# Will this change to a Trainium2 kernel pass its check?

The kernel runs 3 model parts in a row (vith, minicpm2, bitnet) on the 8 cores of one Trainium2 chip. It is written with Tile and Bass and kept as a source tree under src/, which a build step joins into one file. The check builds it, runs it in the instruction-level simulator with the race detector on, and compares the outputs with a reference. The source before the change passes.

## The change

~~~diff
--- a/src/schedule.py
+++ b/src/schedule.py
@@ -30,15 +30,16 @@
     weave(k, "v_kv1", v_qkv.run(k, V1, "vk"), (stream.beside(4), 0, 1), (m_tables.turn(k, banks.TURNS), 0, 1), (b_tables.build(k), 1, 1))
     k.stage = "v_attn"
     mixed, ready = {}, {}
-    q1, oproj0 = v_qkv.run(k, V1, "q", ready, every=5, late=True), v_oproj.run(k, V0, (*banks.PRODUCTS, banks.SUM), mixed, late=True)
-    weave(k, "v_attn", v_attention.run(k, mixed, ready), (q1, 0, 1), (stream.beside(7), 0, 1), (warm(k, banks.SUM, 4, 1), 4, 1), (by(3, oproj0), 7, 1))
+    q1, oproj0 = v_qkv.run(k, V1, "q", ready, every=5, late=True), v_oproj.run(k, V0, (*banks.PRODUCTS, banks.SUM), mixed)
+    weave(k, "v_attn", v_attention.run(k, mixed, ready), (q1, 0, 1), (stream.beside(7), 0, 1), (warm(k, banks.SUM, 4, 1), 4, 1), (by(5, oproj0), 7, 1))
     v_oproj.share(k, V0)
     weave(k, "v_oproj1", v_oproj.run(k, V1, banks=banks.HIGH))
     v_oproj.share(k, V1)
-    weave(k, "v_norm0", v_norms.second(k, V0))
+    keys = [(lo, min(60, lo + 8), (0, 1, 3, 4)[i % 4], i % 2 == 0) for i, lo in enumerate(range(0, 60, 8))]
+    weave(k, "v_keys", b_cache.turns(k, keys[:6]))
+    weave(k, "v_norm0", v_norms.second(k, V0), (warm(k, 3, 3, 2), 0, 1))
     v_norms.share(k, V0)
-    keys = [(lo, min(60, lo + 8), (5, 6, 3, 4)[i % 4], i % 2 == 0) for i, lo in enumerate(range(0, 60, 8))]
-    weave(k, "v_norm1", b_cache.turns(k, keys), (v_norms.second(k, V1), 2, 1), (m_mlp.clear(k), 7, 1))
+    weave(k, "v_norm1", v_norms.second(k, V1), (b_cache.turns(k, keys[6:]), 1, 1), (warm(k, 3, 3, 2), 0, 1), (m_mlp.clear(k), 3, 1))
     v_norms.share(k, V1)
     k.stage = "v_mlp"
     weave(k, "v_up0", v_mlp.up(k, V0), (stream.beside(3), 1, 1))
~~~

## Review

The diff moves the b_cache.turns jobs of keys[:6] ahead of v_norm0 and leaves keys[6:] in v_norm1, changes the bank numbers 5 and 6 of keys to 0 and 1, and drops late=True from the V0 v_oproj.run. Which streams stand around these hunks in src/schedule.py, and what do the imported names b_cache, v_oproj, v_norms and warm refer to?

~~~text
$ cat -n src/schedule.py | sed -n '1,75p'
1	from src.bitnet import cache as b_cache, down as b_down, mix as b_mix, mlp as b_mlp, norms as b_norms, oproj as b_oproj, qkv as b_qkv, rope as b_rope, scores as b_scores, tables as b_tables
2	from src.common import banks, consts, vectors
3	from src.common.matmul import by, warm
4	from src.common.parts import A, B, C, V0, V1
5	from src.common.section import weave
6	from src.minicpm2 import attention as m_attention, mlp as m_mlp, norms as m_norms, oproj as m_oproj, output as m_output, qkv as m_qkv, tables as m_tables
7	from src.vith import attention as v_attention, embed, mlp as v_mlp, norms as v_norms, oproj as v_oproj, output as v_output, qkv as v_qkv
8	STAGES = ["start", "v_qkv", "v_attn", "v_mlp", "m_ab", "m_c", "b_attn", "b_oproj", "b_mlp", "tail", "end"]
9	def _start(k, stream):
10	    embed.load(k)
11	    embed.load_vectors(k)
12	    weave(k, "vectors_clear", vectors.clear(k))
13	    consts.build(k)
14	    stream.now(3)
15	    vectors.load(k)
16	    weave(k, "embed", embed.turn(k))
17	    for half in (V0, V1):
18	        weave(k, f"v_first{half.name}", v_norms.first(k, half), (warm(k, 4, 2, 2), 0, 1))
19	        v_norms.share(k, half)
20	    m_tables.load(k, k.nc.sync)
21	    b_tables.load(k, k.nc.sync)
22	    m_tables.build(k)
23	    weave(k, "warm_start", warm(k, 4, 1, 5))
24	    weave(k, "vectors", vectors.turn(k, 3))
25	    for half in (V0, V1):
26	        weave(k, f"v_bias{half.name}", v_norms.add_bias(k, half, "vith_b_o"))
27	def _vith(k, stream):
28	    k.stage = "v_qkv"
29	    weave(k, "v_qkv0", v_qkv.run(k, V0, "vqk"), (stream.beside(6), 0, 1))
30	    weave(k, "v_kv1", v_qkv.run(k, V1, "vk"), (stream.beside(4), 0, 1), (m_tables.turn(k, banks.TURNS), 0, 1), (b_tables.build(k), 1, 1))
31	    k.stage = "v_attn"
32	    mixed, ready = {}, {}
33	    q1, oproj0 = v_qkv.run(k, V1, "q", ready, every=5, late=True), v_oproj.run(k, V0, (*banks.PRODUCTS, banks.SUM), mixed, late=True)
34	    weave(k, "v_attn", v_attention.run(k, mixed, ready), (q1, 0, 1), (stream.beside(7), 0, 1), (warm(k, banks.SUM, 4, 1), 4, 1), (by(3, oproj0), 7, 1))
35	    v_oproj.share(k, V0)
36	    weave(k, "v_oproj1", v_oproj.run(k, V1, banks=banks.HIGH))
37	    v_oproj.share(k, V1)
38	    weave(k, "v_norm0", v_norms.second(k, V0))
39	    v_norms.share(k, V0)
40	    keys = [(lo, min(60, lo + 8), (5, 6, 3, 4)[i % 4], i % 2 == 0) for i, lo in enumerate(range(0, 60, 8))]
41	    weave(k, "v_norm1", b_cache.turns(k, keys), (v_norms.second(k, V1), 2, 1), (m_mlp.clear(k), 7, 1))
42	    v_norms.share(k, V1)
43	    k.stage = "v_mlp"
44	    weave(k, "v_up0", v_mlp.up(k, V0), (stream.beside(3), 1, 1))
45	    weave(k, "v_down0", v_mlp.down(k, V0), (stream.beside(4), 0, 1))
46	    v_oproj.share(k, V0)
47	    weave(k, "v_up1", v_mlp.up(k, V1, banks=banks.HIGH[:2]), (stream.beside(3), 2, 1))
48	    weave(k, "v_down1", v_mlp.down(k, V1, every=5), (_v0_to_m(k), 1, 1))
49	    m_norms.share(k, A)
50	    m_norms.share(k, B)
51	    v_oproj.share(k, V1)
52	def _v0_to_m(k):
53	    yield from v_output.finish(k, V0)
54	    for part in (A, B):
55	        yield from m_norms.first(k, part, k.dve.count)
56	def _v1_to_m(k):
57	    yield from v_output.finish(k, V1)
58	    yield from m_norms.first(k, C, k.dve.count)
59	def _minicpm2(k, stream):
60	    k.stage = "m_ab"
61	    weave(k, "m_qkva", warm(k, 3, 1, 8), (m_qkv.run(k, A), 0, 1), (m_norms.keep_input(k, A), 0, 1))
62	    weave(k, "m_attna", m_attention.run(k, A), (m_qkv.run(k, B), 0, 1), (stream.beside(8, 2), 0, 1), (v_output.turn(k, V0, (2, 2)), 0, 1))
63	    v_output.store(k, V0)
64	    weave(k, "m_oproja", m_oproj.run(k, A))
65	    m_oproj.share(k, A)
66	    weave(k, "m_firstc", _v1_to_m(k), (m_norms.keep_input(k, B), 3, 1))
67	    m_norms.share(k, C)
68	    weave(k, "m_attnb01", m_attention.run(k, B, (0, 1)), (m_norms.second(k, A), 4, 1), (m_norms.keep_input(k, C), 1, 1), (warm(k, 0, 6, 2), 0, 1), (stream.beside(4), 2, 1))
69	    m_norms.share(k, A)
70	    weave(k, "m_attnb2", m_attention.run(k, B, (2,)), (v_output.turn(k, V1, (2, 2)), 0, 1), (warm(k, 0, 4, 2), 0, 1))
71	    weave(k, "m_gatea", m_mlp.gate_up(k, A, every=12), (stream.beside(3), 0, 1))
72	    v_output.store(k, V1)
73	    weave(k, "m_downa", m_mlp.down(k, A))
74	    m_oproj.share(k, A)
75	    weave(k, "m_oprojb", m_oproj.run(k, B, banks=banks.HIGH))
~~~

Lines 3 and 33-41 of src/schedule.py show that warm and by come from src/common/matmul.py, that late=True and by(3, oproj0) govern the V0 projection, and that keys used banks 5, 6, 3 and 4. How do warm, by and the late argument act in src/common/matmul.py?

~~~text
$ cat -n src/common/matmul.py | sed -n '1,75p'
1	from src.common.section import wait
2	def pipeline(k, groups, banks, take, every=None, late=False, ahead={}):
3	    pe, free, filled, issued = k.nc.tensor, {}, [], 0
4	    def evacuate():
5	        while filled:
6	            g, ps, count = filled.pop(0)
7	            free[banks[g % len(banks)]] = take(g, ps, count)
8	    for g, (rows, cols, products) in enumerate(groups):
9	        if g in ahead:
10	            ahead[g]()
11	        bank = banks[g % len(banks)]
12	        if bank in free:
13	            wait(pe, *free[bank])
14	        ps = k.bank(bank, rows, cols * len(products))
15	        for i, steps in enumerate(products):
16	            for s, (lhsT, rhs) in enumerate(steps):
17	                mm = pe.matmul(ps[:, i * cols : (i + 1) * cols], lhsT=lhsT, rhs=rhs, start=s == 0, stop=s == len(steps) - 1)
18	                issued += 1
19	                if every and issued % every == 0 and (s < len(steps) - 1 or i < len(products) - 1):
20	                    yield
21	        filled.append((g, ps, k.pe.mark(mm)))
22	        if not late:
23	            evacuate()
24	        yield
25	        evacuate()
26	def by(steps, stage):
27	    for i, _ in enumerate(stage):
28	        if i % steps == steps - 1:
29	            yield
30	def warm(k, bank, steps, count):
31	    for step in range(steps):
32	        for _ in range(count):
33	            mm = k.nc.tensor.matmul(k.bank(bank, 128, 512), lhsT=k.sb["ident"][:], rhs=k.sb["filler"][:], start=True, stop=True)
34	        k.pe.mark(mm)
35	        if step == steps - 1:
36	            k.finish(pe=[bank, "ident", "filler"])
37	        yield
~~~

Lines 31-37 of src/common/matmul.py show that warm takes k.bank(bank, 128, 512) for each matmul and calls k.finish for the bank, ident and filler at the last step only; late delays the evacuation past the yield at line 24. From the call b_cache.turns in the hunk: what does it read, write and mark on each bank?

~~~text
$ cat -n src/bitnet/cache.py | sed -n '1,60p'
1	from src.common.section import wait
2	def turns(k, jobs):
3	    nc, free = k.nc, {}
4	    for lo, hi, bank, by_act in jobs:
5	        engine, copy, line = (nc.scalar, nc.scalar.copy, k.act) if by_act else (nc.vector, nc.vector.tensor_copy, k.dve)
6	        if bank in free:
7	            wait(nc.tensor, *free[bank])
8	        ps = k.bank16(bank, 128, (hi - lo) * 128)
9	        for c in range(hi - lo):
10	            tr = nc.tensor.transpose(ps[:, c * 128 : (c + 1) * 128], k.sb["b_kraw"][:, lo + c, :], k.sb["ident"][:])
11	        wait(engine, k.pe, k.pe.mark(tr))
12	        free[bank] = line, line.mark(copy(k.sb["b_kt"][:, lo:hi, :].rearrange("p c s -> p (c s)"), ps))
13	        k.finish(pe=[bank, "b_kraw", "ident"], **{"act" if by_act else "dve": [bank, "b_kt"]})
14	        yield
~~~

Lines 31-37 of src/common/matmul.py rest on k.bank, k.finish and k.pe.mark. Where in src are bank, finish, mark, wait and weave defined, and which lines set the bank groups PRODUCTS, SUM, HIGH and TURNS named in src/schedule.py?

~~~text
$ grep -rnE 'def (bank|finish|mark|wait|weave|share|count|start|write|reach|need)\b|^(PRODUCTS|SUM|HIGH|TURNS|[A-Z]+) *= |^class ' src
src/main.py:10:RECEIVERS = ("v_hall", "v_rs", "m_hall", "m_rs", "b_hall", "b_mine", "b_xs", "b_hidall", "b_outall", "m_rowsall")
src/minicpm2/config.py:1:NAME = "minicpm2"
src/minicpm2/config.py:2:WIDTH = 1536
src/minicpm2/config.py:3:TILES = WIDTH // 128
src/minicpm2/config.py:5:HEADS = 3
src/minicpm2/config.py:6:DIM = 64
src/minicpm2/config.py:7:HIDDEN = 480
src/minicpm2/config.py:10:SCALE = 0.125
src/minicpm2/config.py:11:DAMP = 0.194
src/minicpm2/output.py:10:def finish(k, part, half=None):
src/minicpm2/plan.py:5:SHARDS = {
src/minicpm2/plan.py:9:PARTS = (HEADS + 2) * DIM
src/minicpm2/plan.py:10:ENTRIES = [
src/minicpm2/plan.py:63:LOADS = [
src/minicpm2/qkv.py:4:OUT = ("m_q01", "m_kq")
src/minicpm2/norms.py:8:def share(k, part):
src/minicpm2/oproj.py:12:def share(k, part):
src/schedule.py:8:STAGES = ["start", "v_qkv", "v_attn", "v_mlp", "m_ab", "m_c", "b_attn", "b_oproj", "b_mlp", "tail", "end"]
src/common/parts.py:2:class Part:
src/common/parts.py:12:HALVES = (V0, V1)
src/common/parts.py:13:A = Part("a", 0, 12, 0)
src/common/parts.py:14:B = Part("b", 12, 20, 96)
src/common/parts.py:15:C = Part("c", 32, 32, 256)
src/common/parts.py:16:THIRDS = (A, B, C)
src/common/norm.py:4:WIDE = 12 * 32
src/common/norm.py:6:ENTRIES = [
src/common/section.py:2:SETS = 3
src/common/section.py:3:class Line:
src/common/section.py:6:    def mark(self, inst):
src/common/section.py:10:def wait(engine, line, count):
src/common/section.py:13:class Lines:
src/common/section.py:33:def weave(k, name, main, *others):
src/common/arena.py:3:ALIGN = 64
src/common/arena.py:4:SPARE = 1024
src/common/arena.py:35:class Arena:
src/common/banks.py:1:PRODUCTS = (0, 1)
src/common/banks.py:2:WIDE = (0, 1, 3, 4)
src/common/banks.py:3:HIGH = (3, 4, 5, 6)
src/common/banks.py:4:SUM = 2
src/common/banks.py:6:SCORES = (3, 4, 5)
(114 lines in all)
~~~

Lines 4-14 of src/bitnet/cache.py show transposes of b_kraw into the bank, a copy into b_kt, a wait on the copy's mark when a bank repeats within one turns run, and finish for the bank and the engine; src/common/section.py holds Line, wait, Lines and weave. How do sections order one another, and what does a mark count?

~~~text
$ cat -n src/common/section.py | sed -n '1,75p'
1	from contextlib import contextmanager
2	SETS = 3
3	class Line:
4	    def __init__(self, tc, name):
5	        self.sem, self.count = tc.alloc_semaphore(name), 0
6	    def mark(self, inst):
7	        inst.then_inc(self.sem, 1)
8	        self.count += 1
9	        return self.count
10	def wait(engine, line, count):
11	    if count:
12	        engine.wait_ge(line.sem, count)
13	class Lines:
14	    def __init__(self, tc):
15	        self.sets = [{n: Line(tc, f"{n}{i}") for n in ("pe", "act", "dve", "pool")} for i in range(SETS)]
16	        self.turn = 0
17	    def next(self):
18	        self.turn += 1
19	        lines = self.sets[self.turn % SETS]
20	        for line in lines.values():
21	            line.count = 0
22	        return lines
23	@contextmanager
24	def section(k, name):
25	    lines = k.lines.next()
26	    k.pe, k.act, k.dve, k.pool = (lines[n] for n in ("pe", "act", "dve", "pool"))
27	    k.done = {}
28	    with k.tc.tile_critical(name=name, done=k.done):
29	        yield
30	        for line in lines.values():
31	            if line.count:
32	                k.done.setdefault((line.sem, line.count), [])
33	def weave(k, name, main, *others):
34	    with section(k, name):
35	        for i, _ in enumerate(main):
36	            for stage, first, every in others:
37	                if i >= first and (i - first) % every == 0:
38	                    next(stage, None)
39	        for stage, _, _ in others:
40	            for _ in stage:
41	                pass
~~~

Lines 33-41 of src/common/section.py show one step of main followed by each other stage in argument order, with no wait added, so in the new v_norm1 weave the key turn on bank 3 and warm on bank 3 alternate. Where are k.bank, k.bank16 and k.finish defined, and who else touches b_kt, b_kraw and filler?

~~~text
$ grep -rnE 'bank16|def bank|self\.bank|\bk\.bank *=|def finish|def psum|psum|b_kt\b|b_kraw|"filler"' src
src/minicpm2/output.py:10:def finish(k, part, half=None):
src/minicpm2/tables.py:24:        ps = k.bank16(turn_banks[c], 128, 512)
src/minicpm2/qkv.py:31:    ps = k.bank16(bank, rows, len(tiles) * DIM)
src/common/arena.py:42:        self.banks = [nc.alloc_psum_tensor(f"bank{i}", [128, 512], F32) for i in range(8)]
src/common/rows.py:9:        ps = k.bank16(b, n, w * 128)
src/common/consts.py:10:    ("filler", (128, 512), BF16, "start", "end"),
src/common/consts.py:20:    g.memset(sb["filler"][:], 0.0)
src/common/vectors.py:30:    ps = k.bank16(bank, 128, TOTAL)
src/common/attention.py:40:        ps = k.bank16(banks.TURNS[u % 2], 128, len(unit.starts) * unit.rows)
src/common/attention.py:46:        src = k.bank16(banks.TURNS[u % 2], 128, len(unit.starts) * unit.rows).rearrange("p (c n) -> p c n", n=unit.rows)
src/common/matmul.py:33:            mm = k.nc.tensor.matmul(k.bank(bank, 128, 512), lhsT=k.sb["ident"][:], rhs=k.sb["filler"][:], start=True, stop=True)
src/common/matmul.py:36:            k.finish(pe=[bank, "ident", "filler"])
src/common/kernel.py:6:        self.sb, self.banks = arena, arena.banks
src/common/kernel.py:9:    def bank(self, i, rows, cols, row0=0, col0=0):
src/common/kernel.py:10:        return self.banks[i][row0 : row0 + rows, col0 : col0 + cols]
src/common/kernel.py:11:    def bank16(self, i, rows, cols, row0=0, col0=0):
src/common/kernel.py:12:        view = self.banks[i][row0 : row0 + rows, :].bitcast(BF16)
src/common/kernel.py:14:    def finish(self, **used):
src/common/kernel.py:19:            listed.extend((self.banks[t] if isinstance(t, int) else self.sb[t])[:] for t in things)
src/vith/output.py:6:def finish(k, part):
src/vith/embed.py:16:    ps = k.bank16(bank, 128, TILES * OWN)
src/vith/qkv.py:27:        turned = k.bank16(SUM, 128, 2 * HEADS * DIM)
src/bitnet/mlp.py:26:    turned = k.bank16(B_HID, HID, HID_TILES * SEQS)
src/bitnet/rope.py:9:    ps = k.bank16(B_ROPE[0], 128, slots * MINE)
src/bitnet/plan.py:10:    ("b_kraw", (128, PAIRS, DIM), BF16, "v_qkv", "v_mlp"),
src/bitnet/plan.py:11:    ("b_kt", (128, PAIRS, PAST), BF16, "v_attn", "b_attn"),
src/bitnet/plan.py:56:KEYS = [Load("b_kraw", _pairs("bitnet_k_past"), "v_qkv", cut=6)]
src/bitnet/cache.py:8:        ps = k.bank16(bank, 128, (hi - lo) * 128)
src/bitnet/cache.py:10:            tr = nc.tensor.transpose(ps[:, c * 128 : (c + 1) * 128], k.sb["b_kraw"][:, lo + c, :], k.sb["ident"][:])
src/bitnet/cache.py:12:        free[bank] = line, line.mark(copy(k.sb["b_kt"][:, lo:hi, :].rearrange("p c s -> p (c s)"), ps))
src/bitnet/cache.py:13:        k.finish(pe=[bank, "b_kraw", "ident"], **{"act" if by_act else "dve": [bank, "b_kt"]})
src/bitnet/scores.py:10:        self.turned = k.bank16(turn_bank, 128, HALF)
src/bitnet/scores.py:11:        self.new = k.bank16(turn_bank, 1, HALF, col0=512)
src/bitnet/scores.py:18:            mm = k.nc.tensor.matmul(self.st[:, c : c + 4], lhsT=k.sb["b_kt"][:, pair, :], rhs=q[:, b, h, :], start=True, stop=True)
src/bitnet/scores.py:66:        pe=[*banks, "b_kt", "b_q", "b_prod", "one32", "b_st", "ident32", "ident", "b_p"],
src/bitnet/norms.py:25:    ps = k.bank16(SUM, 128, TILES * MINE)
~~~

The grep shows bank and bank16 in src/common/kernel.py as views of fixed PSUM banks allocated at src/common/arena.py line 42, with no tile slot per call, and b_kraw and b_kt in src/bitnet/plan.py lines 10-11. The v_norm1 main decides when keys[6:] and warm meet on bank 3: what banks, yields and waits on the tensor engine does v_norms.second hold in src/vith/norms.py?

~~~text
$ cat -n src/vith/norms.py | sed -n '1,60p'
1	from src.common import banks, exchange, norm, residual
2	from src.common.hw import ALU
3	from src.common.vectors import column
4	from src.vith.config import TILES
5	def share(k, part):
6	    exchange.gather(k, k.sb[f"v_hall{part.name}"][:], k.sb[f"v_h{part.name}"][:].rearrange("p t n -> p (t n)"))
7	def first(k, part):
8	    x, tag = k.sb["v_xperm"][:, :, part.slots], f"v{part.name}"
9	    squared = yield from norm.center(k, tag, x, x, k.sb["v_ga"][:])
10	    yield from norm.scale(k, tag, k.sb[f"v_h{part.name}"][:], range(TILES), squared, bias=k.sb["v_ba"][:])
11	def add_bias(k, part, name):
12	    x = k.sb[f"v_x{part.name}"]
13	    bias = norm.along(k.sb["vec"][:, column(name)], part.width)
14	    k.dve.mark(k.nc.vector.tensor_tensor(x[:], x[:], bias, op=ALU.add))
15	    k.finish(dve=[f"v_x{part.name}", "vec"])
16	    yield
17	def second(k, part):
18	    n, sb, tag = part.name, k.sb, f"v{part.name}"
19	    x, x16 = sb[f"v_x{n}"][:], sb[f"v_x16{n}"][:]
20	    x_at, x16_at = yield from residual.add(k, x, sb[f"v_rs{n}"][:], banks.SUM, copy16=x16)
21	    squared = yield from norm.center(k, tag, x, x16, sb["vec"][:, column("vith_g_m")], x_at, x16_at)
22	    yield from norm.scale(k, tag, sb[f"v_h{n}"][:], range(TILES), squared, bias=sb["vec"][:, column("vith_b_m")])
23	    yield from add_bias(k, part, "vith_b_down")
~~~

Lines 17-23 of src/vith/norms.py show second passing banks.SUM to residual.add and no tensor wait of its own; what residual.add and norm.center yield is not shown. Hazards named: H1, bank 3 of keys[6] against warm in v_norm1; H2, engine order of oproj0 without late; H3, bank reuse between sections; H4, b_kraw read earlier. How does src/common/kernel.py build finish for H3 and H4?

~~~text
$ cat -n src/common/kernel.py | sed -n '1,60p'
1	from src.common.hw import BF16
2	from src.common.section import Lines
3	class Kernel:
4	    def __init__(self, tc, ins, outs, arena):
5	        self.tc, self.nc, self.ins, self.outs = tc, tc.nc, ins, outs
6	        self.sb, self.banks = arena, arena.banks
7	        self.lines = Lines(tc)
8	        self.dram = {}
9	    def bank(self, i, rows, cols, row0=0, col0=0):
10	        return self.banks[i][row0 : row0 + rows, col0 : col0 + cols]
11	    def bank16(self, i, rows, cols, row0=0, col0=0):
12	        view = self.banks[i][row0 : row0 + rows, :].bitcast(BF16)
13	        return view[:, col0 : col0 + cols]
14	    def finish(self, **used):
15	        for name, things in used.items():
16	            line = getattr(self, name)
17	            assert line.count, name
18	            listed = self.done.setdefault((line.sem, line.count), [])
19	            listed.extend((self.banks[t] if isinstance(t, int) else self.sb[t])[:] for t in things)
20	    def named(self, *aps):
21	        return [self.sb.name_of[ap.tensor.name] for ap in aps]
~~~

Lines 14-19 of src/common/kernel.py show finish listing each bank and tensor under its line's current semaphore count, with no tensor wait added inside a section; how the library treats that list is not shown. For H2, how does v_oproj.run in src/vith/oproj.py, whose late argument the diff drops, evacuate its banks and use the mixed dictionary?

~~~text
$ cat -n src/vith/oproj.py | sed -n '1,50p'
1	from src.common import exchange, partial
2	from src.common.banks import PRODUCTS
3	from src.common.section import wait
4	from src.vith.config import HEADS, TILES
5	def run(k, part, banks=PRODUCTS, mixed=None, late=False):
6	    sb, n = k.sb, part.name
7	    if mixed is not None:
8	        wait(k.nc.tensor, k.act, mixed[n])
9	    yield from partial.project(
10	        k, part, sb[f"v_part{n}"][:], range(TILES),
11	        lambda s, m: sb["v_wo"][:, s, m * 128 : (m + 1) * 128], lambda s: sb[f"v_mix{n}"][:, s, :],
12	        HEADS, banks, ["v_wo", f"v_mix{n}"], late=late,
13	    )
14	def share(k, part):
15	    exchange.swap(k, k.sb[f"v_rs{part.name}"][:], k.sb[f"v_part{part.name}"][:])
~~~

Line 8 of src/vith/oproj.py waits on k.act at mixed[n], and partial.project takes late; the evacuating engine was not shown. For H1, lines 35-38 of src/common/section.py put the keys[6] turn and warm step 1 next to each other at i=1, provided that second yields twice. How many times, and with which waits, does residual.add in src/common/residual.py yield?

~~~text
$ cat -n src/common/residual.py | sed -n '1,50p'
1	from src.common.hw import ALU, CORES
2	from src.common.section import wait
3	def add(k, x, rs, bank, scale=1.0, copy16=None, keep=True):
4	    nc, tiles, n = k.nc, x.shape[1], x.shape[2]
5	    size = tiles * n
6	    assert size <= 512, "one bank"
7	    ps = k.bank(bank, 128, size)
8	    for r in range(CORES):
9	        mm = nc.tensor.matmul(ps, lhsT=k.sb["ident"][:], rhs=rs[:, r, :], start=r == 0, stop=r == CORES - 1)
10	    v = k.pe.mark(mm)
11	    wait(nc.vector, k.pe, v)
12	    x_at = copy_at = 0
13	    for out in ([copy16] if copy16 is not None else []) + ([x] if keep else []):
14	        v = k.dve.mark(nc.vector.scalar_tensor_tensor(out, ps.rearrange("p (t n) -> p t n", n=n), scale, x, op0=ALU.mult, op1=ALU.add))
15	        x_at, copy_at = (v, copy_at) if out is x else (x_at, v)
16	    k.finish(pe=[bank, "ident", *k.named(rs)], dve=[bank, *k.named(x, *([copy16] if copy16 is not None else []))])
17	    yield
18	    return x_at, copy_at
~~~

Line 17 of src/common/residual.py yields once, and line 16 of src/vith/norms.py in add_bias yields again, so i=1 exists; the tensor engine's work at lines 8-10 carries no wait on k.act. H1's pair thus stands adjacent. For H2, which engine evacuates the oproj0 banks in src/common/partial.py, imported at src/vith/oproj.py line 1, and does late change a mark?

~~~text
$ cat -n src/common/partial.py | sed -n '1,50p'
1	from src.common.matmul import pipeline
2	from src.common.section import wait
3	def project(k, part, out, tiles, lhs, rhs, steps, banks, reads, every=None, late=False):
4	    nc, w = k.nc, part.width
5	    view = out.rearrange("p r (t n) -> p r t n", n=w)
6	    each = min(4, 512 // part.count)
7	    cuts = [tiles[i : i + each] for i in range(0, len(tiles), each)]
8	    groups = [(128, part.count, [[(lhs(s, m), rhs(s)) for s in range(steps)] for m in cut]) for cut in cuts]
9	    def take(g, ps, v):
10	        line, engine, copy = (k.act, nc.scalar, nc.scalar.copy) if g % 2 else (k.dve, nc.vector, nc.vector.tensor_copy)
11	        wait(engine, k.pe, v)
12	        dst = view[:, :, cuts[g][0] : cuts[g][-1] + 1, :]
13	        return line, line.mark(copy(dst, ps.rearrange("p (t r n) -> p r t n", t=len(cuts[g]), n=w)))
14	    yield from pipeline(k, groups, banks, take, every, late)
15	    k.finish(pe=[*banks, *reads], dve=[*banks, *k.named(out)], act=[*banks, *k.named(out)])
~~~

Lines 9-15 of src/common/partial.py show group g evacuated by scalar when odd and vector when even, after k.pe v; late moves only the emission, and each wait names a mark emitted earlier, so H2 gives no wait on a later mark there. For H1 and H3: do the documents say whether tile_critical orders instructions inside a section, or only the listed tensors across sections?

~~~text
$ grep -rnE 'tile_critical|[Cc]ritical section|inside a critical' docs
(library or docs, not printed)
~~~

The documents' page on Tile says that Tile adds no waits between the instructions of a tile_critical body, even on one engine; the ordering across sections was not shown in full. H1 is therefore decided, H2 is closed for a wait cycle in the projection, and H3 and H4 stay open. Does the check report the bank 3 race?

## Verdict

1. The change splits keys: six jobs run in v_keys, keys[6:] in v_norm1. Job 6 has index 6 % 4 = 2, so bank 3, by scalar. It also adds warm(k, 3, 3, 2) to v_norm1.
2. Before, v_norm1 had no warm, and src/bitnet/cache.py lines 6-7 made a repeated bank wait for its copy.
3. Now section.py lines 35-38 run warm step 0 at i=0, then at i=1 the key job followed at once by warm step 1. The index i=1 exists: residual.py line 17 and norms.py line 16 both yield.
4. H1, weighing most: cache.py lines 11-12 make scalar wait for the transposes and then read bank 3. matmul.py line 33 writes bank 3 by the tensor engine with no wait; the free dictionary of cache.py is unknown to warm. kernel.py lines 9-13 give both the same fixed bank, and the documents say Tile adds no waits between the instructions of a critical section's body. Nothing orders that read with the write: the hazard fires.
5. H2: partial.py lines 9-13 and matmul.py lines 12-25 wait only on marks emitted earlier, so late and by(5) give the projection no cycle of waits. Attention's use of its banks was not read and stays open.
6. H3 and H4: finish lists banks, b_kraw and b_kt (cache.py line 13); how the library orders sections by it was not read. Both stay open, weighed as likely harmless.
7. Outcome: the race detector likely reports bank 3.

Forecast: data race.

## The check

~~~text
tile_stack_vith_minicpm2_bitnet.py: 50 modules, 1754 lines
E   concourse.bass_interp.WorkerRaceCondition: Worker process crashed during simulation: 1 (exit code 1), 2 (exit code 1), 3 (exit code 1), 4 (exit code 1), 5 (exit code 1), 6 (exit code 1), 7 (exit code 1), 8 (exit code 1)
E   Worker 1 raised bass_rust.PsumBankConflict: PSUM bank conflict (core 0): Activation READ(bank3) and the earlier PE WRITE(bank3) both use PSUM bank 3, partitions 0-31, and nothing orders them: the earlier instruction is PE instruction #437 and engine Activation is only synchronized with PE instructions through #420. Two engines may not access one 2048-byte PSUM bank within the same 32-partition quadrant at the same time, reads included and whether or not their bytes overlap (here partitions 0-127 on PE and 0-127 on Activation): the bank is one single-ported RAM per partition and the hardware does not arbitrate. On trn2 the NEFF runs to completion and NRT reports TRAINIUM_NC_ERROR_TYPE_PSUM_COLLISION (NRT_EXEC_COMPLETED_WITH_ERR, code 1004), a colliding read can return corrupted data and a colliding Activation or DVE write is mostly dropped; measured for every pairing of a PE write, an Activation read or write and a DVE read or write in one block, clean across quadrants and across banks. Order the two with a semaphore wait, or put them on different banks. (neuron-cc's scheduler fen
E   Prior Instruction I-1242 :  PE Matmult out=[dt.float32@bank3_set:[[512, 128], [1, 512]]] in=[dt.bfloat16@timed_kernel/filler_99_set:[[512, 128], [1, 512]], dt.bfloat16@timed_kernel/ident_94_set:[[128, 128], [1, 128]]] start_tensor_calc=True stop_tensor_calc=True tile_size=(128, 128) tile_position=(0, 0)  layer=timed_kernel
E   Current Instruction I-1213 : ACT TensorCopy wait:S[pe1]>=14 out=[dt.bfloat16@timed_kernel/b_kt_216_set+6144:[[7680, 128], [1, 1024]]] in=[dt.bfloat16@bank3_set:[[1024, 128], [1, 1024]]]  update:S[act0]++1 layer=timed_kernel
E   Prior WRITE AP: PhysicalAccessPattern(ap=[[512, 128], [1, 512]], offset=0, dtype=dt.float32, dynamic_ap_info=None, memref='bank3', memsetref='bank3_set', shape_register=None, bass_ap=None)
E   Current READ AP: PhysicalAccessPattern(ap=[[1024, 128], [1, 1024]], offset=0, dtype=dt.bfloat16, dynamic_ap_info=None, memref='bank3', memsetref='bank3_set', shape_register=None, bass_ap=None)
E   Prior Instruction Traceback:
E     File "test_sim_stack_vith_minicpm2_bitnet.py", line 1161, in test_tile_stack_vith_minicpm2_bitnet
E       _rtest()
E     File "test_sim_stack_vith_minicpm2_bitnet.py", line 867, in test_tile_stack_vith_minicpm2_bitnet
E       _ret = tile_stack_vith_minicpm2_bitnet_kernel(tc, ins, outs)
E     File "src/main.py:20, in tile_stack_vith_minicpm2_bitnet_kernel
E       schedule__run(k, common_stream__Stream(k, vith_plan__LOADS + bitnet_plan__KEYS + minicpm2_plan__LOADS + bitnet_plan__LOADS, schedule__STAGES))
E     File "src/schedule.py:133, in schedule__run
E       schedule___vith(k, stream)
E     File "src/schedule.py:42, in schedule___vith
E       common_section__weave(k, "v_norm1", vith_norms__second(k, common_parts__V1), (bitnet_cache__turns(k, keys[6:]), 1, 1), (common_matmul__warm(k, 3, 3, 2), 0, 1), (minicpm2_mlp__clear(k), 3, 1))
E     File "src/common/section.py:38, in common_section__weave
E       next(stage, None)
E     File "src/common/matmul.py:33, in common_matmul__warm
E       mm = k.nc.tensor.matmul(k.bank(bank, 128, 512), lhsT=k.sb["ident"][:], rhs=k.sb["filler"][:], start=True, stop=True)
E   Current Instruction Traceback:
E     File "test_sim_stack_vith_minicpm2_bitnet.py", line 1161, in test_tile_stack_vith_minicpm2_bitnet
E       _rtest()
E     File "test_sim_stack_vith_minicpm2_bitnet.py", line 867, in test_tile_stack_vith_minicpm2_bitnet
E       _ret = tile_stack_vith_minicpm2_bitnet_kernel(tc, ins, outs)
E     File "src/main.py:20, in tile_stack_vith_minicpm2_bitnet_kernel
E       schedule__run(k, common_stream__Stream(k, vith_plan__LOADS + bitnet_plan__KEYS + minicpm2_plan__LOADS + bitnet_plan__LOADS, schedule__STAGES))
E     File "src/schedule.py:133, in schedule__run
E       schedule___vith(k, stream)
E     File "src/schedule.py:42, in schedule___vith
E       common_section__weave(k, "v_norm1", vith_norms__second(k, common_parts__V1), (bitnet_cache__turns(k, keys[6:]), 1, 1), (common_matmul__warm(k, 3, 3, 2), 0, 1), (minicpm2_mlp__clear(k), 3, 1))
E     File "src/common/section.py:38, in common_section__weave
E       next(stage, None)
E     File "src/bitnet/cache.py:12, in bitnet_cache__turns
E       free[bank] = line, line.mark(copy(k.sb["b_kt"][:, lo:hi, :].rearrange("p c s -> p (c s)"), ps))
E   (The other workers' errors are in this exception's `raised`, and on stderr.)
1 failed
~~~

## Finding the cause

The run confirms the race on bank 3 between the scalar copy at src/bitnet/cache.py line 12 and the warm matmul at src/common/matmul.py line 33 in v_norm1. A cure moves one of the two to another bank, so which banks do norm.center and norm.scale in src/common/norm.py, the parts of v_norms.second, use?

~~~text
$ grep -rnE 'bank|SUM|STATS|yield|tensor\.matmul|wait\(|finish' src/common/norm.py
1:from src.common import banks
19:        mm = k.nc.tensor.matmul(ps, lhsT=k.sb["ones"][:], rhs=src[:, t, :], start=i == 0, stop=i == len(tiles) - 1)
23:    wait(act, k.pe, after)
25:    wait(act, k.act, v)
30:    mean = k.bank(banks.LN_STAT, 128, n)
31:    wait(nc.tensor, k.dve, x16_at)
33:    wait(nc.vector, k.dve, x_at)
34:    wait(nc.vector, k.pe, v)
36:    wait(nc.scalar, k.dve, v)
38:    wait(nc.vector, k.act, v)
40:    k.finish(pe=[banks.LN_STAT, "ones", *k.named(x16)], dve=[banks.LN_STAT, f"nm_xg_{tag}", *k.named(x, gain)], act=[f"nm_sq_{tag}", f"nm_xg_{tag}"])
41:    yield
54:    wait(nc.scalar, k.dve, x_at)
55:    wait(nc.vector, k.dve, x_at)
59:    k.finish(act=[f"nm_sq_{tag}", *k.named(x)], dve=[f"nm_xg_{tag}", *k.named(x, gain)])
60:    yield
62:def scale(k, tag, out, tiles_of, squared, bias=None, bank=banks.SUM):
66:    bank = bank if bias is None else banks.LN_STAT
67:    row, ps = k.sb[f"nm_row_{tag}"][:, 0:n], k.bank(bank, 128, n, col0=256)
68:    wait(nc.tensor, k.act, squared)
71:    wait(nc.vector, k.act, v)
72:    wait(nc.vector, k.dve, k.dve.count)
77:        wait(nc.vector, k.dve, v)
79:    k.finish(pe=[bank, "ones", f"nm_sq_{tag}"], act=[bank, "eps", f"nm_row_{tag}"], dve=[f"nm_row_{tag}", f"nm_xg_{tag}", *k.named(out, *([bias] if bias is not None else []))])
80:    yield
~~~

Lines 30 and 66-67 of src/common/norm.py put the norm's statistics on banks.LN_STAT, with the SUM bank used by residual.add; the number of LN_STAT was not shown. Which bank number does src/common/banks.py give LN_STAT, and which numbers remain free of SUM, LN_STAT and the key banks 3 and 4?

~~~text
$ cat -n src/common/banks.py | sed -n '1,30p'
1	PRODUCTS = (0, 1)
2	WIDE = (0, 1, 3, 4)
3	HIGH = (3, 4, 5, 6)
4	SUM = 2
5	LN_STAT = 7
6	SCORES = (3, 4, 5)
7	TURNS = (6, 7)
8	B_QKV, B_OPROJ = 0, 7
9	B_ROPE = (0, 1)
10	B_KEYS, B_ROWS, B_BACK = (2, 3), (4, 5), (6, 7)
11	B_MIX = (7, 5)
12	B_GATE, B_UP, B_HID = 4, 5, 6
13	B_DOWN = 7
~~~

Lines 4-5 of src/common/banks.py give SUM 2 and LN_STAT 7, so with key banks 3 and 4 the numbers 0, 1, 5 and 6 are left over in v_norm1, provided that m_mlp.clear, its remaining stage, takes none of them. What does clear in src/minicpm2/mlp.py touch?

~~~text
$ grep -rnE 'def |bank|memset|finish|mark' src/minicpm2/mlp.py
2:from src.common.banks import PRODUCTS
7:def gate_up(k, part, lo=0, hi=HID_TILES, every=None):
17:    def take(g, ps, v):
25:            gated[m] = k.act.mark(nc.scalar.activation(gate, ps, FN.Silu))
32:        multiplied[m] = k.dve.mark(nc.vector.tensor_tensor(out, gate, ps, op=ALU.mult))
35:    k.finish(pe=[*PRODUCTS, "m_wgate", "m_wup", f"m_hall{n}"], act=[*PRODUCTS, "m_gate"], dve=[*PRODUCTS, "m_gate", f"m_hid{n}"])
36:def halves(first):
38:def clear(k):
39:    k.dve.mark(k.nc.vector.memset(k.sb["m_wdown"][0:32, HID_TILES - 1, :], 0.0))
40:    k.dve.mark(k.nc.vector.memset(k.sb["m_wo2"][64:128, :], 0.0))
41:    k.finish(dve=["m_wdown", "m_wo2"])
43:def down(k, part, every=None, banks=PRODUCTS, half=None):
49:        HID_TILES, banks, ["m_wdown", f"m_hid{n}"], every,
51:def share_half(k, part, first):
~~~

Lines 38-41 of src/minicpm2/mlp.py show clear working on m_wdown and m_wo2 by vector memsets, with no PSUM bank. On the lines read, v_norm1 thus uses 2, 7, 3 and 4 besides warm, leaving bank 5 free within the section. Does the check pass with the warm stage of v_norm1 on bank 5?

The message names the Activation read of bank 3 (src/bitnet/cache.py line 12, the b_kt copy) against the PE write of bank 3 (src/common/matmul.py line 33) with nothing ordering them. The changed v_norm1 line of src/schedule.py, line 42, weaves b_cache.turns(k, keys[6:]) and warm(k, 3, 3, 2). Job 6 has index 6 % 4 = 2 and so bank 3, by scalar. At i=1 weave issues its transposes and copy, then at once warm's next matmuls on bank 3. The copy waits for the transposes, but the tensor engine waits for no copy: the free dictionary at cache.py line 3 guards jobs of its own turns generator alone, and Tile adds no waits between the instructions of the section's body. The PE therefore overwrites bank 3 while the scalar engine may still be reading it.

~~~diff
--- a/src/schedule.py
+++ b/src/schedule.py
@@ -39,7 +39,7 @@
     weave(k, "v_keys", b_cache.turns(k, keys[:6]))
     weave(k, "v_norm0", v_norms.second(k, V0), (warm(k, 3, 3, 2), 0, 1))
     v_norms.share(k, V0)
-    weave(k, "v_norm1", v_norms.second(k, V1), (b_cache.turns(k, keys[6:]), 1, 1), (warm(k, 3, 3, 2), 0, 1), (m_mlp.clear(k), 3, 1))
+    weave(k, "v_norm1", v_norms.second(k, V1), (b_cache.turns(k, keys[6:]), 1, 1), (warm(k, 5, 3, 2), 0, 1), (m_mlp.clear(k), 3, 1))
     v_norms.share(k, V1)
     k.stage = "v_mlp"
     weave(k, "v_up0", v_mlp.up(k, V0), (stream.beside(3), 1, 1))
~~~

The check likely passes. Within v_norm1 bank 3 is then written by the key transposes and read by their copy, which waits for them, while warm writes bank 5, which no other stage read there uses. A hazard between sections or in v_attn, left open in the review, could still show.

~~~text
tile_stack_vith_minicpm2_bitnet.py: 50 modules, 1754 lines
Relative error of output 0 in the simulator: 3.357e-03
Relative error of output 1 in the simulator: 3.805e-03
Relative error of output 2 in the simulator: 6.495e-03
1 passed
~~~

## Why

In the changed v_norm1 weave of src/schedule.py, job 6 of keys and warm(k, 3, 3, 2) both used PSUM bank 3. The scalar copy at src/bitnet/cache.py line 12 waits for its transposes, but no wait orders it with the later warm matmul at src/common/matmul.py line 33; the free dictionary in cache.py guards that turns generator's own jobs. The first run reported a PsumBankConflict: warm's PE write was #437, and Activation was only synchronized with PE through #420. The message does not name the warm step. Changing warm's bank from 3 to 5 in that line, with nothing else altered, made the check pass.

To carry away: in v_norm1, a key job sharing its bank with warm, with no wait between them, failed, while key banks that no other stage there used held, before the change and in the passing version.

Read before the verdict: src/schedule.py:1-75, src/common/matmul.py:1-75, src/bitnet/cache.py:1-60, src/common/section.py:1-75, src/vith/norms.py:1-60, src/common/kernel.py:1-60, src/vith/oproj.py:1-50, src/common/residual.py:1-50, src/common/partial.py:1-50.
